# Will this change to a Trainium2 kernel pass its check?

The kernel runs 4 model parts in a row (moonenc, mixerb, ret350, qwenmoe) on the 8 cores of one Trainium2 chip. It is written with Tile and Bass and kept as a source tree under src/, which a build step joins into one file. The check builds it, runs it in the instruction-level simulator with the race detector on, and compares the outputs with a reference. The source before the change passes.

## The change

~~~diff
--- a/src/qwenmoe/attention.py
+++ b/src/qwenmoe/attention.py
@@ -1,44 +1,71 @@
 from src.common import vectors
 from src.common.base import ACT, ALU, AX, BF16, F32
 from src.qwenmoe.config import HEADS, TOKENS
-BLOCKS = ((0, 0), (1, 0), (1, 1))
-def scores(k, h):
-    nc, qT, kT = k.nc, k.buf("qw.qT"), k.buf("qw.kT")
-    rows = slice(64 * h, 64 * (h + 1))
-    ps = k.bank(3 + h, (128, 2, TOKENS), F32)
-    for j in range(2):
-        n, own = 128 * (j + 1), slice(128 * j, 128 * (j + 1))
+TURNS = ((0, 0), (1, 0), (1, 1))
+TILES = [(h, j) for h in range(HEADS) for j in range(2)]
+NAMES = ("scored", "topped", "lit", "scaled", "turned", "copied0", "copied1", "mixed", "out")
+class Attention:
+    def __init__(self, k):
+        self.k, self.nc = k, k.nc
+        self.qT, self.kT, self.v, self.top, self.sum, self.p, self.pT, self.mixT = (k.buf("qw." + n) for n in ("qT", "kT", "v", "max", "sum", "p", "pT", "mixT"))
+        self.ident, self.mask = k.buf("ident"), k.buf("qw.mask")
+        self.scores, self.flat, self.out = ([k.bank(b + h, s, d) for h in range(HEADS)] for b, s, d in ((3, (128, 2, TOKENS), F32), (5, (128, 3, 128), BF16), (0, (128, TOKENS), F32)))
+        self.sem = {n: k.signal("qwen_" + n) for n in NAMES}
+    def done(self):
+        lists = {
+            ("scored", 4): [self.qT, self.kT, self.mask],
+            ("topped", 4): self.scores,
+            ("lit", 4): [*self.scores, self.top],
+            ("scaled", 4): [self.p, self.sum],
+            ("turned", 2): [self.p, self.ident],
+            ("copied0", 1): [self.flat[0], self.pT],
+            ("copied1", 1): [self.flat[1], self.pT],
+            ("mixed", 2): [self.v, self.pT],
+            ("out", 2): [*self.out, self.mixT, self.k.buf("columns")],
+        }
+        return {(self.sem[n], count): [t[:] for t in tiles] for (n, count), tiles in lists.items()}
+    def score(self, i, h, j):
+        nc, ps, n, own = self.nc, self.scores[h], 128 * (j + 1), slice(128 * j, 128 * (j + 1))
+        rows = slice(64 * h, 64 * (h + 1))
         for s in range(2):
-            nc.tensor.matmul(ps[:, j, 0:n], lhsT=qT[rows, s, own], rhs=kT[rows, s, 0:n], start=s == 0, stop=False, skip_group_check=True)
-        nc.tensor.matmul(ps[:, j, own], lhsT=k.buf("ident")[:], rhs=k.buf("qw.mask")[:], start=False, stop=True, skip_group_check=True)
-        nc.vector.tensor_reduce(k.buf("qw.max")[:, h, j : j + 1], ps[:, j, 0:n], axis=AX.X, op=ALU.max, negate=True)
-    return ps
-def weights(k, h, ps):
-    nc, p, total = k.nc, k.buf("qw.p"), k.buf("qw.sum")
-    for j in range(2):
-        n = 128 * (j + 1)
-        nc.scalar.activation(p[:, h, j, 0:n], ps[:, j, 0:n], ACT.Exp, bias=k.buf("qw.max")[:, h, j : j + 1], accum_out=total[:, h, j : j + 1])
-    nc.vector.reciprocal(total[:, h, :], total[:, h, :])
-    for j in range(2):
-        n = 128 * (j + 1)
-        nc.vector.tensor_scalar(p[:, h, j, 0:n], p[:, h, j, 0:n], total[:, h, j : j + 1], None, op0=ALU.mult)
-def mixed(k, h):
-    nc, p, pT, v = k.nc, k.buf("qw.p"), k.buf("qw.pT"), k.buf("qw.v")
-    ps = k.bank(5 + h, (128, 3, 128), BF16)
-    for b, (j, i) in enumerate(BLOCKS):
-        nc.tensor.transpose(ps[:, b, :], p[:, h, j, 128 * i : 128 * (i + 1)], k.buf("ident")[:])
-    nc.vector.tensor_copy(pT[:, h], ps[:])
-    out = k.bank(h, (128, TOKENS), F32)
-    cols = slice(128 * h, 128 * (h + 1))
-    nc.tensor.matmul(out[:], lhsT=v[:, 0, cols], rhs=pT[:, h, 0:2].rearrange("p b t -> p (b t)"), start=True, stop=False, skip_group_check=True)
-    nc.tensor.matmul(out[:, 128:], lhsT=v[:, 1, cols], rhs=pT[:, h, 2], start=False, stop=True, skip_group_check=True)
-    nc.scalar.activation(k.buf("qw.mixT")[:, h], out[:], ACT.Identity, bias=vectors.columns(k, "qwenmoe_b_v")[:, h : h + 1])
+            nc.tensor.matmul(ps[:, j, 0:n], lhsT=self.qT[rows, s, own], rhs=self.kT[rows, s, 0:n], start=s == 0, stop=False, skip_group_check=True)
+        nc.tensor.matmul(ps[:, j, own], lhsT=self.ident[:], rhs=self.mask[:], start=False, stop=True, skip_group_check=True).then_inc(self.sem["scored"], 1)
+        nc.vector.wait_ge(self.sem["scored"], i + 1)
+        nc.vector.tensor_reduce(self.top[:, h, j : j + 1], ps[:, j, 0:n], axis=AX.X, op=ALU.max, negate=True).then_inc(self.sem["topped"], 1)
+        nc.scalar.wait_ge(self.sem["topped"], i + 1)
+        nc.scalar.activation(self.p[:, h, j, 0:n], ps[:, j, 0:n], ACT.Exp, bias=self.top[:, h, j : j + 1], accum_out=self.sum[:, h, j : j + 1]).then_inc(self.sem["lit"], 1)
+    def scale(self, h):
+        nc = self.nc
+        nc.vector.wait_ge(self.sem["lit"], 2 * (h + 1))
+        nc.vector.reciprocal(self.sum[:, h, :], self.sum[:, h, :])
+        for j in range(2):
+            p = self.p[:, h, j, 0 : 128 * (j + 1)]
+            nc.vector.tensor_scalar(p, p, self.sum[:, h, j : j + 1], None, op0=ALU.mult).then_inc(self.sem["scaled"], 1)
+    def turn(self, h):
+        nc = self.nc
+        nc.tensor.wait_ge(self.sem["scaled"], 2 * (h + 1))
+        for b, (j, i) in enumerate(TURNS):
+            last = nc.tensor.transpose(self.flat[h][:, b, :], self.p[:, h, j, 128 * i : 128 * (i + 1)], self.ident[:])
+        last.then_inc(self.sem["turned"], 1)
+        engine, copy = ((nc.scalar, nc.scalar.copy), (nc.vector, nc.vector.tensor_copy))[h]
+        engine.wait_ge(self.sem["turned"], h + 1)
+        copy(self.pT[:, h], self.flat[h][:]).then_inc(self.sem[f"copied{h}"], 1)
+    def mix(self, h):
+        nc, out, cols = self.nc, self.out[h], slice(128 * h, 128 * (h + 1))
+        nc.tensor.wait_ge(self.sem[f"copied{h}"], 1)
+        nc.tensor.matmul(out[:], lhsT=self.v[:, 0, cols], rhs=self.pT[:, h, 0:2].rearrange("p b t -> p (b t)"), start=True, stop=False, skip_group_check=True)
+        nc.tensor.matmul(out[:, 128:], lhsT=self.v[:, 1, cols], rhs=self.pT[:, h, 2], start=False, stop=True, skip_group_check=True).then_inc(self.sem["mixed"], 1)
+        nc.scalar.wait_ge(self.sem["mixed"], h + 1)
+        bias = vectors.columns(self.k, "qwenmoe_b_v")[:, h : h + 1]
+        nc.scalar.activation(self.mixT[:, h], out[:], ACT.Identity, bias=bias).then_inc(self.sem["out"], 1)
 def emit(k):
-    ps = [scores(k, h) for h in range(HEADS)]
-    for h in range(HEADS):
-        weights(k, h, ps[h])
-    for h in range(HEADS):
-        mixed(k, h)
+    a = Attention(k)
+    with k.tc.tile_critical(name="qwen_attention", done=a.done()):
+        for i, (h, j) in enumerate(TILES):
+            a.score(i, h, j)
+        for step in (a.scale, a.turn, a.mix):
+            for h in range(HEADS):
+                step(h)
     flat = lambda n: k.buf(n)[:].rearrange("p h t -> p (h t)")
     k.exchange.gather(k.buf("qw.mixall")[:].rearrange("p r h t -> p r (h t)"), flat("qw.mixT"), "R p f -> S p R f")
 
--- a/src/ret350/retention.py
+++ b/src/ret350/retention.py
@@ -1,28 +1,39 @@
 from src.common.base import ALU, F32
 from src.common.kernel import LOG_EXP
-from src.common.matmul import accumulate
 from src.ret350.config import BLOCKS, HALF, KSCALE, TOKENS
+ORDER = (2, 3, 0, 1)
+OUT = ((2, ORDER[:2]), (3, ORDER[:2]), (0, ORDER), (1, ORDER))
+NAMES = ("fed", "faded", "mixed", "measured", "copied")
+def halves(t):
+    return t.rearrange("p (m u h) -> p u m h", u=2, h=2)
 def emit(k):
     nc = k.nc
-    qT, kT, v, pT, mix, stats = (k.buf("rt." + n) for n in ("qT", "kT", "v", "pT", "mix", "stats"))
-    parts = lambda t: t.rearrange("p (m u h) -> p u m h", u=2, h=2)
-    for u in (2, 3, 0, 1):
-        ps, fade = k.bank(u, (128, TOKENS), F32), k.buf("rt.fade")[:, u % 2, :]
-        own = slice(u, None, BLOCKS)
-        if u >= 2:
-            accumulate(nc, ps[:], [(kT[:, s, own], qT[:, s, :]) for s in range(2)])
-            nc.vector.scalar_tensor_tensor(pT[:, u, :], ps[:], KSCALE, fade, op0=ALU.mult, op1=ALU.mult)
-        else:
-            half = ps[:, 0 : TOKENS // 2]
-            accumulate(nc, half, [(kT[:, s, own], parts(qT[:, s, :])[:, 0]) for s in range(2)])
-            nc.vector.scalar_tensor_tensor(parts(pT[:, u, :])[:, 0], half.rearrange("p (m h) -> p m h", h=2), KSCALE, parts(fade)[:, 1], op0=ALU.mult, op1=ALU.mult)
+    qT, kT, v, pT, mix, stats, fade = (k.buf("rt." + n) for n in ("qT", "kT", "v", "pT", "mix", "stats", "fade"))
+    scores = {u: k.bank(u, (128, TOKENS), F32) for u in ORDER}
+    out = [k.bank(4 + u, (128, HALF), F32) for u in range(BLOCKS)]
+    fed, faded, mixed, measured, copied = (k.signal("ret_" + n) for n in NAMES)
+    done = {(fed, BLOCKS): [qT, kT], (faded, BLOCKS): [fade, *scores.values()], (mixed, BLOCKS): [pT, v], (measured, BLOCKS): [stats, *out], (copied, BLOCKS): [mix, *out]}
+    with k.tc.tile_critical(name="retention", done={key: [t[:] for t in tiles] for key, tiles in done.items()}):
+        for i, u in enumerate(ORDER):
+            for s in range(2):
+                q = qT[:, s, :] if u >= 2 else halves(qT[:, s, :])[:, 0]
+                ps = scores[u][:] if u >= 2 else scores[u][:, 0 : TOKENS // 2]
+                last = nc.tensor.matmul(ps, lhsT=kT[:, s, u::BLOCKS], rhs=q, start=s == 0, stop=s == 1)
+            last.then_inc(fed, 1)
+            nc.vector.wait_ge(fed, i + 1)
+            table = fade[:, u % 2, :]
+            args = (pT[:, u, :], ps, table) if u >= 2 else (halves(pT[:, u, :])[:, 0], ps.rearrange("p (m h) -> p m h", h=2), halves(table)[:, 1])
+            nc.vector.scalar_tensor_tensor(args[0], args[1], KSCALE, args[2], op0=ALU.mult, op1=ALU.mult).then_inc(faded, 1)
+        for i, (block, seen) in enumerate(OUT):
+            nc.tensor.wait_ge(faded, len(seen))
+            for n, u in enumerate(seen):
+                last = nc.tensor.matmul(out[block][:], lhsT=pT[:, u, block::BLOCKS], rhs=v[:, u, :], start=n == 0, stop=n == len(seen) - 1)
+            last.then_inc(mixed, 1)
+            nc.vector.wait_ge(mixed, i + 1)
+            nc.vector.bn_stats(stats[:, block, :], out[block][:]).then_inc(measured, 1)
+            nc.scalar.wait_ge(measured, i + 1)
+            nc.scalar.copy(mix[:, block, :], out[block][:]).then_inc(copied, 1)
     k.table(LOG_EXP)
-    for b, seen in ((1, (2, 3)), (0, (2, 3, 0, 1))):
-        ps = k.bank(4 + b, (128, 2, HALF), F32)
-        for h in range(2):
-            accumulate(nc, ps[:, h, :], [(pT[:, u, 2 * b + h :: BLOCKS], v[:, u, :]) for u in seen])
-            nc.vector.bn_stats(stats[:, 2 * b + h, :], ps[:, h, :])
-        nc.scalar.copy(mix[:, 2 * b : 2 * b + 2, :], ps[:])
     k.exchange.scatter(k.buf("rt.statsall")[:], stats[:], "R (S a) u c -> S (u a) R c")
     k.exchange.scatter(k.buf("rt.mixall")[:], mix[:], "R (S a) u c -> S (u a) R c")
     k.warm(14, 3)
~~~

## Review

Nothing has been printed yet beyond the change itself, which moves the qwenmoe attention and the ret350 retention into tile_critical blocks with hand-set semaphores. Where do tile_critical, signal and bank appear in src/?

~~~text
$ grep -rnE 'tile_critical|def signal|def bank|\.signal\(|alloc_semaphore' src
src/common/arena.py:53:    def bank(self, first, shape, dtype):
src/common/stream.py:35:        self.ring = [tc.alloc_semaphore(f"stream{i}") for i in range(RING)]
src/common/stream.py:48:        with self.tc.tile_critical(name="load_" + names[0].replace(".", "_"), done={(sem, DMA_INC * len(todo)): [self.arena.get(n)[:] for n in names]}) as section:
src/common/mlp.py:20:    fed, summed, lit, over = (k.signal("mlp_" + n) for n in ("fed", "summed", "lit", "over"))
src/common/mlp.py:26:    with k.tc.tile_critical(name="mlp", done=done):
src/common/signals.py:6:            self.known[name] = self.tc.alloc_semaphore(name)
src/common/kernel.py:13:    def bank(self, first, shape, dtype):
src/moonenc/attention.py:14:        self.sem = {n: k.signal("attn_" + n) for n in NAMES}
src/moonenc/attention.py:69:    with k.tc.tile_critical(name="attention", done=a.done()):
~~~

The grep showed bank in arena.py and kernel.py. How does arena.py place the buffers and the PSUM banks?

~~~text
$ cat -n src/common/arena.py | sed -n '1,80p'
1	from dataclasses import dataclass
2	from src.common.base import PSUM, nbytes
3	SBUF_BYTES = 205 * 1024
4	BANK_BYTES = 2048
5	BANKS = 8
6	ALIGN = 64
7	@dataclass(frozen=True)
8	class Buf:
9	    name: str
10	    shape: tuple
11	    dtype: object
12	    first: str
13	    last: str
14	    @property
15	    def size(self):
16	        n = nbytes(self.dtype)
17	        for d in self.shape[1:]:
18	            n *= d
19	        return -(-n // ALIGN) * ALIGN
20	def solve(bufs, stages):
21	    at = {s: i for i, s in enumerate(stages)}
22	    placed, offsets = [], {}
23	    for b in sorted(bufs, key=lambda b: (-b.size, at[b.first])):
24	        assert b.name not in offsets and at[b.first] <= at[b.last], b
25	        taken = sorted((o, o + p.size) for o, p in placed if at[p.first] <= at[b.last] and at[b.first] <= at[p.last])
26	        offset = 0
27	        for low, high in taken:
28	            if offset + b.size <= low:
29	                break
30	            offset = max(offset, high)
31	        placed.append((offset, b))
32	        offsets[b.name] = offset
33	    return offsets, max(o + p.size for o, p in placed)
34	class Arena:
35	    def __init__(self, tc, stack, bufs, stages):
36	        self.bufs = {b.name: b for b in bufs}
37	        self.stages = stages
38	        self.offsets, self.used = solve(bufs, stages)
39	        assert self.used <= SBUF_BYTES, f"the plan needs {self.used} of {SBUF_BYTES} bytes"
40	        self.sbuf = stack.enter_context(tc.tile_pool(name="arena", bufs=1))
41	        self.psum = stack.enter_context(tc.tile_pool(name="banks", bufs=1, space=PSUM))
42	        self.stage = stages[0]
43	        self.live, self.count = {}, 0
44	    def enter(self, stage):
45	        self.stage = stage
46	    def get(self, name):
47	        b, at = self.bufs[name], self.stages.index
48	        assert at(b.first) <= at(self.stage) <= at(b.last), f"{name} used in {self.stage}, planned {b.first}..{b.last}"
49	        if name not in self.live:
50	            tag = name.replace(".", "_")
51	            self.live[name] = self.sbuf.tile(list(b.shape), b.dtype, name=tag, tag=tag, offset=self.offsets[name])
52	        return self.live[name]
53	    def bank(self, first, shape, dtype):
54	        self.count += 1
55	        tag = f"bank{first}_{self.count}"
56	        return self.psum.tile(list(shape), dtype, name=tag, tag=tag, offset=first * BANK_BYTES)
~~~

Open hazards: same-engine reads after writes such as reciprocal before tensor_scalar, and the PSUM banks of both sections. Where does the library define tile_critical?

~~~text
$ grep -rnE 'tile_critical|class .*Critical|same.engine|done_' lib/concourse
(library or docs, not printed)
~~~

The same hazards depend on what the documentation says of manual sections. Which pages in docs/ speak of tile_critical, of its done argument and of order on one engine?

~~~text
$ grep -rnE 'tile_critical|done=|same engine|in order|pipelin' docs
(library or docs, not printed)
~~~

docs/SKILL.md line 168 points to the page programming-models/02-tile.md on critical sections. Which lines of that page treat critical sections and the done argument?

~~~text
$ grep -rnE '[Cc]ritical' docs/trainium-docs/programming-models/02-tile.md
(library or docs, not printed)
~~~

The docs grep pointed to engines/02-vector-engine.md line 355, in a section on consecutive Vector instructions that no wait separates. What do that section and the lines before it say on a small per-partition operand read right after it is written on the same engine?

~~~text
$ cat -n docs/trainium-docs/engines/02-vector-engine.md | sed -n '310,372p'
(library or docs, not printed)
~~~

02-vector-engine.md line 325 reports a measurement on trn2 in the default relaxed ordering mode: a tensor_reduce statistic that the very next vector instruction takes as its per-partition scalar, with no semaphore in between, arrives stale; 02-tile.md line 118 says Tile puts no waits between the instructions of a section's body. What do that page's rules on critical sections say of done and of entry waits?

~~~text
$ cat -n docs/trainium-docs/programming-models/02-tile.md | sed -n '114,178p'
(library or docs, not printed)
~~~

02-tile.md line 169 leaves order inside a section to the kernel. The change's scale step runs reciprocal and then tensor_scalar on nc.vector with no wait between. Which lines of race_detector.pyi decide whether same-engine accesses count as ordered?

~~~text
$ grep -rnE 'engine|pipeline|order|drain' lib/concourse/race_detector.pyi
(library or docs, not printed)
~~~

The pyi grep pointed to race_detector.pyi line 45, where unordered accesses of two engines to one PSUM bank, in the same quadrant of 32 partitions, count even without shared bytes; the score tiles j = 0 and j = 1 share one bank. Which conditions and exemptions does that file give?

~~~text
$ cat -n lib/concourse/race_detector.pyi | sed -n '18,76p'
(library or docs, not printed)
~~~

For the reciprocal and tensor_scalar pair and the shared score bank, which documentation lines say what the race detector reports?

~~~text
$ grep -rnE 'race detector|PSUM bank|same bank|one bank' docs/trainium-docs
(library or docs, not printed)
~~~

race_detector.pyi lines 44 to 49 make it a race when two engines access the same quadrant of one bank unordered, reads included. The grep pointed to memories/02-psum.md line 183 for the rule and its exceptions. Does that section exempt two engines on different columns of one bank?

~~~text
$ cat -n docs/trainium-docs/memories/02-psum.md | sed -n '183,225p'
(library or docs, not printed)
~~~

02-psum.md line 206 gives no column exemption. Shapes decide whether two score tiles share one bank. What values do HEADS, TOKENS, HALF and BLOCKS take in the qwenmoe and ret350 configurations?

~~~text
$ grep -rnE '^(HEADS|TOKENS|HALF|BLOCKS|KSCALE|COLS|HEAD)\b|TOKENS.*=|HEADS.*=' src
src/qwenmoe/config.py:1:TOKENS, ROWS, BLOCKS = 256, 32, 2
src/qwenmoe/config.py:3:HEADS, HEAD = 2, 128
src/qwenmoe/config.py:4:COLS = HEADS * HEAD
src/qwenmoe/attention.py:4:BLOCKS = ((0, 0), (1, 0), (1, 1))
src/mixerb/config.py:1:TOKENS, WIDTH, Y = 640, 768, 416
src/ret350/config.py:1:TOKENS, FIRST, ROWS, BLOCKS = 512, 128, 64, 4
src/ret350/config.py:4:HEADS, DK, DV, HALF = 4, 256, 512, 256
src/ret350/config.py:10:KSCALE = 0.0625
src/ret350/start.py:15:        k.nc.gpsimd.iota(out, pattern=[[2, TOKENS // 4], [-256, 2], [1, 2]], base=256 - h, channel_multiplier=-2)
src/common/tokens.py:4:BLOCKS = ROWS // BLOCK
src/moonenc/config.py:2:TOKENS, WIDTH, HEADS, HEAD = 640, 416, 8, 52
src/moonenc/attention.py:5:HALF = TOKENS // 2
src/moonenc/attention.py:53:        nc.scalar.activation(self.pT[:, j, 384:TOKENS], ps[:, 1, 0:256], ACT.Exp, scale=SCALE).then_inc(self.sem["lit"], 1)
~~~

Config values put score tiles (128, 2, 256) of 4-byte F32 at 2 * 256 * 4 = 2048 bytes, one bank. Of the hazards, the score bank stays unguarded, the reciprocal pair has no wait, and the rest have matching waits or counts.

## Verdict

1. Both stages become tile_critical sections with done; 02-tile.md line 118 says Tile adds no waits between body instructions, and before the change it ordered the accesses to each score bank.
2. Weightiest risk: self.scores[h] is (128, 2, 256) F32, 2 * 256 * 4 = 2048 bytes, so j = 0 and j = 1 share bank 3 + h (arena.py lines 4 and 56). The score method places no wait on the tensor engine: after incrementing scored for j = 0 it writes j = 1, while nc.vector reduces j = 0 and nc.scalar exponentiates it. Also, nc.vector reduces j = 1 without waiting for lit from j = 0. 02-psum.md line 206 and PsumBankConflict count unordered accesses of two engines to one bank and quadrant whatever the bytes. It fires.
3. scale runs reciprocal on sum, then tensor_scalar reading it as pointer operand, with no wait. 02-vector-engine.md line 325 measured a like read, of a tensor_reduce statistic, as stale in the default relaxed ordering mode; a report is likely, but the detector's handling was not read.
4. Retention: each score and out tile has its own bank; fed, faded, mixed and measured order tensor, vector and scalar accesses. Counts of 4 match four increments each. Closed.
5. Semaphores: attention counts match (4, 4, 4, 4, 2, 1, 1, 2, 2). Entry waits come from Tile (02-tile.md line 153). No engine waits on a later increment of its own. Deadlock is unlikely.
6. Outcome: data race in qwen attention.

Forecast: data race.

## The check

~~~text
tile_stack_moonenc_mixerb_ret350_qwenmoe.py: 51 modules, 1414 lines
E   concourse.bass_interp.WorkerRaceCondition: Worker process crashed during simulation: 1 (exit code 1), 2 (exit code 1), 3 (exit code 1), 4 (exit code 1), 5 (exit code 1), 6 (exit code 1), 7 (exit code 1), 8 (exit code 1)
E   Worker 1 raised bass_rust.PsumBankConflict: PSUM bank conflict (core 0): DVE READ(bank3_99_3573) and the earlier PE WRITE(bank3_99_3573) both use PSUM bank 3, partitions 0-31, and nothing orders them: the earlier instruction is PE instruction #2210 and engine DVE is only synchronized with PE instructions through #2207. Two engines may not access one 2048-byte PSUM bank within the same 32-partition quadrant at the same time, reads included and whether or not their bytes overlap (here partitions 0-127 on PE and 0-127 on DVE): the bank is one single-ported RAM per partition and the hardware does not arbitrate. On trn2 the NEFF runs to completion and NRT reports TRAINIUM_NC_ERROR_TYPE_PSUM_COLLISION (NRT_EXEC_COMPLETED_WITH_ERR, code 1004), a colliding read can return corrupted data and a colliding Activation or DVE write is mostly dropped; measured for every pairing of a PE write, an Activation read or write and a DVE read or write in one block, clean across quadrants and across banks. Order the two with a semaphore wait, or put them on different banks. (neuron-cc's scheduler fences
E   Prior Instruction I-3590 :  PE Matmult out=[dt.float32@bank3_99_3573_set+384:[[512, 128], [1, 128]]] in=[dt.bfloat16@qw_mask_2790_set:[[128, 128], [1, 128]], dt.bfloat16@ident_119_set:[[128, 128], [1, 128]]] start_tensor_calc=False stop_tensor_calc=True tile_size=(128, 128) tile_position=(0, 0)  update:S[qwen_scored]++1 layer=timed_kernel/qw.attn
E   Current Instruction I-3585 : DVE TensorReduce wait:S[PE_88]>=688 out=[dt.float32@qw_max_3568_set:[[4, 128], [1, 1]]] in=[dt.float32@bank3_99_3573_set:[[512, 128], [1, 128]]] op=AluOpType.max axis=AxisListType.X negate=True  update:S[qwen_topped]++1 layer=timed_kernel/qw.attn
E   Prior WRITE AP: PhysicalAccessPattern(ap=[[512, 128], [1, 128]], offset=384, dtype=dt.float32, dynamic_ap_info=None, memref='bank3_99_3573', memsetref='bank3_99_3573_set', shape_register=None, bass_ap=None)
E   Current READ AP: PhysicalAccessPattern(ap=[[512, 128], [1, 128]], offset=0, dtype=dt.float32, dynamic_ap_info=None, memref='bank3_99_3573', memsetref='bank3_99_3573_set', shape_register=None, bass_ap=None)
E   Prior Instruction Traceback:
E     File "test_sim_stack_moonenc_mixerb_ret350_qwenmoe.py", line 1161, in test_tile_stack_moonenc_mixerb_ret350_qwenmoe
E       _rtest()
E     File "test_sim_stack_moonenc_mixerb_ret350_qwenmoe.py", line 867, in test_tile_stack_moonenc_mixerb_ret350_qwenmoe
E       _ret = tile_stack_moonenc_mixerb_ret350_qwenmoe_kernel(tc, ins, outs)
E     File "src/main.py:8, in tile_stack_moonenc_mixerb_ret350_qwenmoe_kernel
E       schedule__run(tc, stack, {name: whole(t) for name, t in ins.items()}, [whole(t) for t in outs])
E     File "src/schedule.py:86, in schedule__run
E       step()
E     File "src/schedule.py:73, in <lambda>
E       out["qw.attn"] = [lambda: store(0, 0, 5), lambda: store(1, 0, 5), lambda: store(2, 128, 4), lambda: qwenmoe_attention__emit(k)]
E     File "src/qwenmoe/attention.py:65, in qwenmoe_attention__emit
E       a.score(i, h, j)
E     File "src/qwenmoe/attention.py:32, in score
E       nc.tensor.matmul(ps[:, j, own], lhsT=self.ident[:], rhs=self.mask[:], start=False, stop=True, skip_group_check=True).then_inc(self.sem["scored"], 1)
E   Current Instruction Traceback:
E     File "test_sim_stack_moonenc_mixerb_ret350_qwenmoe.py", line 1161, in test_tile_stack_moonenc_mixerb_ret350_qwenmoe
E       _rtest()
E     File "test_sim_stack_moonenc_mixerb_ret350_qwenmoe.py", line 867, in test_tile_stack_moonenc_mixerb_ret350_qwenmoe
E       _ret = tile_stack_moonenc_mixerb_ret350_qwenmoe_kernel(tc, ins, outs)
E     File "src/main.py:8, in tile_stack_moonenc_mixerb_ret350_qwenmoe_kernel
E       schedule__run(tc, stack, {name: whole(t) for name, t in ins.items()}, [whole(t) for t in outs])
E     File "src/schedule.py:86, in schedule__run
E       step()
E     File "src/schedule.py:73, in <lambda>
E       out["qw.attn"] = [lambda: store(0, 0, 5), lambda: store(1, 0, 5), lambda: store(2, 128, 4), lambda: qwenmoe_attention__emit(k)]
E     File "src/qwenmoe/attention.py:65, in qwenmoe_attention__emit
E       a.score(i, h, j)
E     File "src/qwenmoe/attention.py:34, in score
E       nc.vector.tensor_reduce(self.top[:, h, j : j + 1], ps[:, j, 0:n], axis=common_base__AX.X, op=common_base__ALU.max, negate=True).then_inc(self.sem["topped"], 1)
E   (The other workers' errors are in this exception's `raised`, and on stderr.)
1 failed
~~~

## Finding the cause

The output bears out the forecast: PsumBankConflict on bank 3, the mask matmul of j = 1 against the reduce of j = 0. Its cause needs four separate banks or waits. Still open is the reciprocal pair on nc.vector; which lib lines say how unsynchronised accesses of one engine are treated?

~~~text
$ grep -rnE '[Ss]ame.engine.*(RAW|race|order|hazard|wait|sem)|self.?wait|(RAW|read.after.write).*[Ss]ame.engine|pipelined engine' lib/concourse
(library or docs, not printed)
~~~

Moving two score tiles to other banks asks which banks are free in this stage. Which lines of src/ name bank numbers for the helpers norms, hand_over and vectors, whose bank is a parameter?

~~~text
$ grep -rnE 'hand_over\.|norms\.|vectors\.make|residual\(' src
src/qwenmoe/norm.py:15:def residual(k):
src/schedule.py:38:        vectors.make(k, 5)
src/schedule.py:67:    out["rt.qkvg"] = [lambda: qkvg.emit(k), lambda: hand_over.tokens_first(k, k.buf("y1")[:], k.buf("y1T")[:], 6, nc.scalar.copy)]
src/schedule.py:72:    out["qw.qkv"] = [lambda: hand_over.tokens_first(k, k.buf("y2")[:], k.buf("y2T")[:], 3, nc.scalar.copy), lambda: qwen_qkv.emit(k), lambda: qwen_norm.residual(k), lambda: send(2)]
~~~

The page 04-gpsimd-engine.md line 145 mentions a detector report on an unwaited pair. Does that passage cover one engine reading what it wrote, and does it speak of the vector engine?

~~~text
$ cat -n docs/trainium-docs/engines/04-gpsimd-engine.md | sed -n '136,150p'
(library or docs, not printed)
~~~

The patch must match the changed file exactly. How do lines 1 to 71 of the changed src/qwenmoe/attention.py read, with the score tiles, the done lists and the scale step?

~~~text
$ cat -n src/qwenmoe/attention.py | sed -n '1,72p'
1	from src.common import vectors
2	from src.common.base import ACT, ALU, AX, BF16, F32
3	from src.qwenmoe.config import HEADS, TOKENS
4	TURNS = ((0, 0), (1, 0), (1, 1))
5	TILES = [(h, j) for h in range(HEADS) for j in range(2)]
6	NAMES = ("scored", "topped", "lit", "scaled", "turned", "copied0", "copied1", "mixed", "out")
7	class Attention:
8	    def __init__(self, k):
9	        self.k, self.nc = k, k.nc
10	        self.qT, self.kT, self.v, self.top, self.sum, self.p, self.pT, self.mixT = (k.buf("qw." + n) for n in ("qT", "kT", "v", "max", "sum", "p", "pT", "mixT"))
11	        self.ident, self.mask = k.buf("ident"), k.buf("qw.mask")
12	        self.scores, self.flat, self.out = ([k.bank(b + h, s, d) for h in range(HEADS)] for b, s, d in ((3, (128, 2, TOKENS), F32), (5, (128, 3, 128), BF16), (0, (128, TOKENS), F32)))
13	        self.sem = {n: k.signal("qwen_" + n) for n in NAMES}
14	    def done(self):
15	        lists = {
16	            ("scored", 4): [self.qT, self.kT, self.mask],
17	            ("topped", 4): self.scores,
18	            ("lit", 4): [*self.scores, self.top],
19	            ("scaled", 4): [self.p, self.sum],
20	            ("turned", 2): [self.p, self.ident],
21	            ("copied0", 1): [self.flat[0], self.pT],
22	            ("copied1", 1): [self.flat[1], self.pT],
23	            ("mixed", 2): [self.v, self.pT],
24	            ("out", 2): [*self.out, self.mixT, self.k.buf("columns")],
25	        }
26	        return {(self.sem[n], count): [t[:] for t in tiles] for (n, count), tiles in lists.items()}
27	    def score(self, i, h, j):
28	        nc, ps, n, own = self.nc, self.scores[h], 128 * (j + 1), slice(128 * j, 128 * (j + 1))
29	        rows = slice(64 * h, 64 * (h + 1))
30	        for s in range(2):
31	            nc.tensor.matmul(ps[:, j, 0:n], lhsT=self.qT[rows, s, own], rhs=self.kT[rows, s, 0:n], start=s == 0, stop=False, skip_group_check=True)
32	        nc.tensor.matmul(ps[:, j, own], lhsT=self.ident[:], rhs=self.mask[:], start=False, stop=True, skip_group_check=True).then_inc(self.sem["scored"], 1)
33	        nc.vector.wait_ge(self.sem["scored"], i + 1)
34	        nc.vector.tensor_reduce(self.top[:, h, j : j + 1], ps[:, j, 0:n], axis=AX.X, op=ALU.max, negate=True).then_inc(self.sem["topped"], 1)
35	        nc.scalar.wait_ge(self.sem["topped"], i + 1)
36	        nc.scalar.activation(self.p[:, h, j, 0:n], ps[:, j, 0:n], ACT.Exp, bias=self.top[:, h, j : j + 1], accum_out=self.sum[:, h, j : j + 1]).then_inc(self.sem["lit"], 1)
37	    def scale(self, h):
38	        nc = self.nc
39	        nc.vector.wait_ge(self.sem["lit"], 2 * (h + 1))
40	        nc.vector.reciprocal(self.sum[:, h, :], self.sum[:, h, :])
41	        for j in range(2):
42	            p = self.p[:, h, j, 0 : 128 * (j + 1)]
43	            nc.vector.tensor_scalar(p, p, self.sum[:, h, j : j + 1], None, op0=ALU.mult).then_inc(self.sem["scaled"], 1)
44	    def turn(self, h):
45	        nc = self.nc
46	        nc.tensor.wait_ge(self.sem["scaled"], 2 * (h + 1))
47	        for b, (j, i) in enumerate(TURNS):
48	            last = nc.tensor.transpose(self.flat[h][:, b, :], self.p[:, h, j, 128 * i : 128 * (i + 1)], self.ident[:])
49	        last.then_inc(self.sem["turned"], 1)
50	        engine, copy = ((nc.scalar, nc.scalar.copy), (nc.vector, nc.vector.tensor_copy))[h]
51	        engine.wait_ge(self.sem["turned"], h + 1)
52	        copy(self.pT[:, h], self.flat[h][:]).then_inc(self.sem[f"copied{h}"], 1)
53	    def mix(self, h):
54	        nc, out, cols = self.nc, self.out[h], slice(128 * h, 128 * (h + 1))
55	        nc.tensor.wait_ge(self.sem[f"copied{h}"], 1)
56	        nc.tensor.matmul(out[:], lhsT=self.v[:, 0, cols], rhs=self.pT[:, h, 0:2].rearrange("p b t -> p (b t)"), start=True, stop=False, skip_group_check=True)
57	        nc.tensor.matmul(out[:, 128:], lhsT=self.v[:, 1, cols], rhs=self.pT[:, h, 2], start=False, stop=True, skip_group_check=True).then_inc(self.sem["mixed"], 1)
58	        nc.scalar.wait_ge(self.sem["mixed"], h + 1)
59	        bias = vectors.columns(self.k, "qwenmoe_b_v")[:, h : h + 1]
60	        nc.scalar.activation(self.mixT[:, h], out[:], ACT.Identity, bias=bias).then_inc(self.sem["out"], 1)
61	def emit(k):
62	    a = Attention(k)
63	    with k.tc.tile_critical(name="qwen_attention", done=a.done()):
64	        for i, (h, j) in enumerate(TILES):
65	            a.score(i, h, j)
66	        for step in (a.scale, a.turn, a.mix):
67	            for h in range(HEADS):
68	                step(h)
69	    flat = lambda n: k.buf(n)[:].rearrange("p h t -> p (h t)")
70	    k.exchange.gather(k.buf("qw.mixall")[:].rearrange("p r h t -> p r (h t)"), flat("qw.mixT"), "R p f -> S p R f")
~~~

The lib grep and the GpSimd passage did not show how the detector treats one vector instruction reading what the last one wrote; that pair stays open. The printed file confirms that line 12 gives two score tiles one bank. Does a bank for each of the four tiles remove the conflict?

The message names PSUM bank 3: the DVE TensorReduce of score tile h = 0, j = 0 (line 34) and the PE mask matmul of j = 1 at offset 384 (line 32), with nothing ordering them. Line 12 of the change makes each scores bank (128, 2, TOKENS) F32, 2 * 256 * 4 = 2048 bytes, so both j share it. In score, nc.tensor has no wait; after incrementing scored for i = 0 it goes on to i = 1 while nc.vector reduces i = 0. Likewise nc.vector at i = 1 waits for scored and not for lit of i = 0. Before the change, outside a section, Tile ordered these accesses; between the instructions of the tile_critical body at line 63 it does not. A bank for each tile keeps the chain scored, topped, lit as its order and leaves the tensor engine free to run ahead.

~~~diff
--- a/src/qwenmoe/attention.py
+++ b/src/qwenmoe/attention.py
@@ -9,7 +9,8 @@
         self.k, self.nc = k, k.nc
         self.qT, self.kT, self.v, self.top, self.sum, self.p, self.pT, self.mixT = (k.buf("qw." + n) for n in ("qT", "kT", "v", "max", "sum", "p", "pT", "mixT"))
         self.ident, self.mask = k.buf("ident"), k.buf("qw.mask")
-        self.scores, self.flat, self.out = ([k.bank(b + h, s, d) for h in range(HEADS)] for b, s, d in ((3, (128, 2, TOKENS), F32), (5, (128, 3, 128), BF16), (0, (128, TOKENS), F32)))
+        self.scores = [k.bank(b, (128, TOKENS), F32) for b in (3, 4, 7, 2)]
+        self.flat, self.out = ([k.bank(b + h, s, d) for h in range(HEADS)] for b, s, d in ((5, (128, 3, 128), BF16), (0, (128, TOKENS), F32)))
         self.sem = {n: k.signal("qwen_" + n) for n in NAMES}
     def done(self):
         lists = {
@@ -25,15 +26,15 @@
         }
         return {(self.sem[n], count): [t[:] for t in tiles] for (n, count), tiles in lists.items()}
     def score(self, i, h, j):
-        nc, ps, n, own = self.nc, self.scores[h], 128 * (j + 1), slice(128 * j, 128 * (j + 1))
+        nc, ps, n, own = self.nc, self.scores[i], 128 * (j + 1), slice(128 * j, 128 * (j + 1))
         rows = slice(64 * h, 64 * (h + 1))
         for s in range(2):
-            nc.tensor.matmul(ps[:, j, 0:n], lhsT=self.qT[rows, s, own], rhs=self.kT[rows, s, 0:n], start=s == 0, stop=False, skip_group_check=True)
-        nc.tensor.matmul(ps[:, j, own], lhsT=self.ident[:], rhs=self.mask[:], start=False, stop=True, skip_group_check=True).then_inc(self.sem["scored"], 1)
+            nc.tensor.matmul(ps[:, 0:n], lhsT=self.qT[rows, s, own], rhs=self.kT[rows, s, 0:n], start=s == 0, stop=False, skip_group_check=True)
+        nc.tensor.matmul(ps[:, own], lhsT=self.ident[:], rhs=self.mask[:], start=False, stop=True, skip_group_check=True).then_inc(self.sem["scored"], 1)
         nc.vector.wait_ge(self.sem["scored"], i + 1)
-        nc.vector.tensor_reduce(self.top[:, h, j : j + 1], ps[:, j, 0:n], axis=AX.X, op=ALU.max, negate=True).then_inc(self.sem["topped"], 1)
+        nc.vector.tensor_reduce(self.top[:, h, j : j + 1], ps[:, 0:n], axis=AX.X, op=ALU.max, negate=True).then_inc(self.sem["topped"], 1)
         nc.scalar.wait_ge(self.sem["topped"], i + 1)
-        nc.scalar.activation(self.p[:, h, j, 0:n], ps[:, j, 0:n], ACT.Exp, bias=self.top[:, h, j : j + 1], accum_out=self.sum[:, h, j : j + 1]).then_inc(self.sem["lit"], 1)
+        nc.scalar.activation(self.p[:, h, j, 0:n], ps[:, 0:n], ACT.Exp, bias=self.top[:, h, j : j + 1], accum_out=self.sum[:, h, j : j + 1]).then_inc(self.sem["lit"], 1)
     def scale(self, h):
         nc = self.nc
         nc.vector.wait_ge(self.sem["lit"], 2 * (h + 1))
~~~

The bank conflict on the score tiles disappears, since banks 3, 4, 7 and 2 each hold one tile. The check likely passes; the open risk is a report on sum, which tensor_scalar reads right after reciprocal on nc.vector without a wait.

~~~text
tile_stack_moonenc_mixerb_ret350_qwenmoe.py: 51 modules, 1415 lines
E   concourse.bass_interp.WorkerRaceCondition: Worker process crashed during simulation: 1 (exit code 1), 2 (exit code 1), 3 (exit code 1), 4 (exit code 1), 5 (exit code 1), 6 (exit code 1), 7 (exit code 1), 8 (exit code 1)
E   Worker 1 raised bass_rust.RaceCondition: Single-core race (core 0)
E   READ(qw_sum_3569) without proper synchronization with prior op WRITE(qw_sum_3569) which is DVE instruction #164, but this READ is only synchronized with DVE instructions through #161.
E   Prior Instruction I-3612 : DVE Reciprocal wait:S[qwen_lit]>=2 out=[dt.float32@qw_sum_3569_set:[[4, 128], [1, 2]]] in=[dt.float32@qw_sum_3569_set:[[4, 128], [1, 2]]]  layer=timed_kernel/qw.attn
E   Current Instruction I-3613 : DVE TensorScalarPtr out=[dt.bfloat16@qw_p_3570_set:[[1024, 128], [1, 128]]] in=[dt.bfloat16@qw_p_3570_set:[[1024, 128], [1, 128]], dt.float32@qw_sum_3569_set:[[4, 128], [1, 1]]] op0=AluOpType.mult reverse0=False op1=AluOpType.bypass reverse1=False apply_transpose=False is_tensor_scalar_addr=False is_scalar_tensor_tensor=False is_tensor_tensor_scan=False negate_second_output=False  update:S[qwen_scaled]++1 layer=timed_kernel/qw.attn
E   Prior WRITE AP: PhysicalAccessPattern(ap=[[4, 128], [1, 2]], offset=0, dtype=dt.float32, dynamic_ap_info=None, memref='qw_sum_3569', memsetref='qw_sum_3569_set', shape_register=None, bass_ap=None)
E   Current READ AP: PhysicalAccessPattern(ap=[[4, 128], [1, 1]], offset=0, dtype=dt.float32, dynamic_ap_info=None, memref='qw_sum_3569', memsetref='qw_sum_3569_set', shape_register=None, bass_ap=None)
E   Shadow view of prior WRITE:2122
E   Shadow view of current READ:2115
E   Prior Instruction Traceback:
E     File "test_sim_stack_moonenc_mixerb_ret350_qwenmoe.py", line 1161, in test_tile_stack_moonenc_mixerb_ret350_qwenmoe
E       _rtest()
E     File "test_sim_stack_moonenc_mixerb_ret350_qwenmoe.py", line 867, in test_tile_stack_moonenc_mixerb_ret350_qwenmoe
E       _ret = tile_stack_moonenc_mixerb_ret350_qwenmoe_kernel(tc, ins, outs)
E     File "src/main.py:8, in tile_stack_moonenc_mixerb_ret350_qwenmoe_kernel
E       schedule__run(tc, stack, {name: whole(t) for name, t in ins.items()}, [whole(t) for t in outs])
E     File "src/schedule.py:86, in schedule__run
E       step()
E     File "src/schedule.py:73, in <lambda>
E       out["qw.attn"] = [lambda: store(0, 0, 5), lambda: store(1, 0, 5), lambda: store(2, 128, 4), lambda: qwenmoe_attention__emit(k)]
E     File "src/qwenmoe/attention.py:69, in qwenmoe_attention__emit
E       step(h)
E     File "src/qwenmoe/attention.py:41, in scale
E       nc.vector.reciprocal(self.sum[:, h, :], self.sum[:, h, :])
E   Current Instruction Traceback:
E     File "test_sim_stack_moonenc_mixerb_ret350_qwenmoe.py", line 1161, in test_tile_stack_moonenc_mixerb_ret350_qwenmoe
E       _rtest()
E     File "test_sim_stack_moonenc_mixerb_ret350_qwenmoe.py", line 867, in test_tile_stack_moonenc_mixerb_ret350_qwenmoe
E       _ret = tile_stack_moonenc_mixerb_ret350_qwenmoe_kernel(tc, ins, outs)
E     File "src/main.py:8, in tile_stack_moonenc_mixerb_ret350_qwenmoe_kernel
E       schedule__run(tc, stack, {name: whole(t) for name, t in ins.items()}, [whole(t) for t in outs])
E     File "src/schedule.py:86, in schedule__run
E       step()
E     File "src/schedule.py:73, in <lambda>
E       out["qw.attn"] = [lambda: store(0, 0, 5), lambda: store(1, 0, 5), lambda: store(2, 128, 4), lambda: qwenmoe_attention__emit(k)]
E     File "src/qwenmoe/attention.py:69, in qwenmoe_attention__emit
E       step(h)
E     File "src/qwenmoe/attention.py:44, in scale
E       nc.vector.tensor_scalar(p, p, self.sum[:, h, j : j + 1], None, op0=common_base__ALU.mult).then_inc(self.sem["scaled"], 1)
E   caused by RuntimeError: in instruction I-3613: OpDebugInfo(OpDebugInfoData { op_name: None, tensorizer_id: None, filename: Some("tile_stack_moonenc_mixerb_ret350_qwenmoe.py"), lineno: Some(913), bass_funcname: Some("qwenmoe_attention__Attention.scale"), kernel_name: Some("test_tile_stack_moonenc_mixerb_ret350_qwenmoe:timed_kernel/qw.attn"), 
E   (The other workers' errors are in this exception's `raised`, and on stderr.)
1 failed
~~~

The four banks removed the bank report: the run reached scale and raised a RaceCondition on qw_sum between DVE Reciprocal and the TensorScalarPtr behind it. That answers the point left open: the detector counted this unwaited read on one engine. Does a semaphore between the two let the check pass?

The message names qw_sum: the TensorScalarPtr of scale (line 44, the first of the j loop for h = 0) reads it, and DVE instruction 164, the Reciprocal at line 41, wrote it; the read is synchronised with DVE instructions only through 161. Between the instructions of the tile_critical body Tile adds no waits, not even within one engine, and the change put none between reciprocal and tensor_scalar, where ordinary Tile code got one for the data edge. The wait on lit at line 40 covers the scalar engine's accumulation, not the reciprocal. A semaphore that reciprocal increments, one per head, and that nc.vector awaits at h + 1 orders the pair. It is listed in done at its total of 2, one increment for each of HEADS = 2, with no tiles, because scaled already covers sum.

~~~diff
--- a/src/qwenmoe/attention.py
+++ b/src/qwenmoe/attention.py
@@ -3,7 +3,7 @@
 from src.qwenmoe.config import HEADS, TOKENS
 TURNS = ((0, 0), (1, 0), (1, 1))
 TILES = [(h, j) for h in range(HEADS) for j in range(2)]
-NAMES = ("scored", "topped", "lit", "scaled", "turned", "copied0", "copied1", "mixed", "out")
+NAMES = ("scored", "topped", "lit", "inverted", "scaled", "turned", "copied0", "copied1", "mixed", "out")
 class Attention:
     def __init__(self, k):
         self.k, self.nc = k, k.nc
@@ -17,6 +17,7 @@
             ("scored", 4): [self.qT, self.kT, self.mask],
             ("topped", 4): self.scores,
             ("lit", 4): [*self.scores, self.top],
+            ("inverted", 2): [],
             ("scaled", 4): [self.p, self.sum],
             ("turned", 2): [self.p, self.ident],
             ("copied0", 1): [self.flat[0], self.pT],
@@ -38,7 +39,8 @@
     def scale(self, h):
         nc = self.nc
         nc.vector.wait_ge(self.sem["lit"], 2 * (h + 1))
-        nc.vector.reciprocal(self.sum[:, h, :], self.sum[:, h, :])
+        nc.vector.reciprocal(self.sum[:, h, :], self.sum[:, h, :]).then_inc(self.sem["inverted"], 1)
+        nc.vector.wait_ge(self.sem["inverted"], h + 1)
         for j in range(2):
             p = self.p[:, h, j, 0 : 128 * (j + 1)]
             nc.vector.tensor_scalar(p, p, self.sum[:, h, j : j + 1], None, op0=ALU.mult).then_inc(self.sem["scaled"], 1)
~~~

The report on qw_sum disappears, because each tensor_scalar then runs behind a wait that its head's reciprocal satisfies. The check likely passes; the rest of the attention section and the comparison of outputs with the reference remain unseen.

~~~text
tile_stack_moonenc_mixerb_ret350_qwenmoe.py: 51 modules, 1417 lines
Relative error of output 0 in the simulator: 4.237e-03
Relative error of output 1 in the simulator: 5.106e-03
Relative error of output 2 in the simulator: 7.607e-03
Relative error of output 3 in the simulator: 8.337e-03
1 passed
~~~

The fix was run again with one part left out at a time (lines of the changed kernel):
- src/qwenmoe/attention.py:6: needed; without it: E   KeyError: 'inverted'
- src/qwenmoe/attention.py:12: needed; without it: E   IndexError: slice (Some(0), Some(128), None) for dimension 1 is out of range [0, 2] for [128, 2, 256]
- src/qwenmoe/attention.py:19: not needed, the check passes without it.
- src/qwenmoe/attention.py:28: needed; without it: E   concourse._compat.FailWithoutRetryException: tile_critical(done=...) section critical_3581_qwen_attention (traced at src/qwenmoe/attention.py:65): no instruction of the body reads or writes bank7_
- src/qwenmoe/attention.py:31: needed; without it: E   IndexError: too many indices for AP: access pattern is 2-dimensional, but 3 were indexed
- src/qwenmoe/attention.py:34: needed; without it: E   IndexError: too many indices for AP: access pattern is 2-dimensional, but 3 were indexed
- src/qwenmoe/attention.py:36: needed; without it: E   IndexError: too many indices for AP: access pattern is 2-dimensional, but 3 were indexed
- src/qwenmoe/attention.py:40: needed; without it: E   concourse.bass_interp.WorkerRaceCondition: Worker process crashed during simulation: 1 (exit code 1), 2 (exit code 1), 3 (exit code 1), 4 (exit code 1), 5 (exit code 1), 6 (exit code 1), 7 (exit c

What is left of the fix, which passes:

~~~diff
--- a/src/qwenmoe/attention.py
+++ b/src/qwenmoe/attention.py
@@ -3,13 +3,14 @@
 from src.qwenmoe.config import HEADS, TOKENS
 TURNS = ((0, 0), (1, 0), (1, 1))
 TILES = [(h, j) for h in range(HEADS) for j in range(2)]
-NAMES = ("scored", "topped", "lit", "scaled", "turned", "copied0", "copied1", "mixed", "out")
+NAMES = ("scored", "topped", "lit", "inverted", "scaled", "turned", "copied0", "copied1", "mixed", "out")
 class Attention:
     def __init__(self, k):
         self.k, self.nc = k, k.nc
         self.qT, self.kT, self.v, self.top, self.sum, self.p, self.pT, self.mixT = (k.buf("qw." + n) for n in ("qT", "kT", "v", "max", "sum", "p", "pT", "mixT"))
         self.ident, self.mask = k.buf("ident"), k.buf("qw.mask")
-        self.scores, self.flat, self.out = ([k.bank(b + h, s, d) for h in range(HEADS)] for b, s, d in ((3, (128, 2, TOKENS), F32), (5, (128, 3, 128), BF16), (0, (128, TOKENS), F32)))
+        self.scores = [k.bank(b, (128, TOKENS), F32) for b in (3, 4, 7, 2)]
+        self.flat, self.out = ([k.bank(b + h, s, d) for h in range(HEADS)] for b, s, d in ((5, (128, 3, 128), BF16), (0, (128, TOKENS), F32)))
         self.sem = {n: k.signal("qwen_" + n) for n in NAMES}
     def done(self):
         lists = {
@@ -25,19 +26,20 @@
         }
         return {(self.sem[n], count): [t[:] for t in tiles] for (n, count), tiles in lists.items()}
     def score(self, i, h, j):
-        nc, ps, n, own = self.nc, self.scores[h], 128 * (j + 1), slice(128 * j, 128 * (j + 1))
+        nc, ps, n, own = self.nc, self.scores[i], 128 * (j + 1), slice(128 * j, 128 * (j + 1))
         rows = slice(64 * h, 64 * (h + 1))
         for s in range(2):
-            nc.tensor.matmul(ps[:, j, 0:n], lhsT=self.qT[rows, s, own], rhs=self.kT[rows, s, 0:n], start=s == 0, stop=False, skip_group_check=True)
-        nc.tensor.matmul(ps[:, j, own], lhsT=self.ident[:], rhs=self.mask[:], start=False, stop=True, skip_group_check=True).then_inc(self.sem["scored"], 1)
+            nc.tensor.matmul(ps[:, 0:n], lhsT=self.qT[rows, s, own], rhs=self.kT[rows, s, 0:n], start=s == 0, stop=False, skip_group_check=True)
+        nc.tensor.matmul(ps[:, own], lhsT=self.ident[:], rhs=self.mask[:], start=False, stop=True, skip_group_check=True).then_inc(self.sem["scored"], 1)
         nc.vector.wait_ge(self.sem["scored"], i + 1)
-        nc.vector.tensor_reduce(self.top[:, h, j : j + 1], ps[:, j, 0:n], axis=AX.X, op=ALU.max, negate=True).then_inc(self.sem["topped"], 1)
+        nc.vector.tensor_reduce(self.top[:, h, j : j + 1], ps[:, 0:n], axis=AX.X, op=ALU.max, negate=True).then_inc(self.sem["topped"], 1)
         nc.scalar.wait_ge(self.sem["topped"], i + 1)
-        nc.scalar.activation(self.p[:, h, j, 0:n], ps[:, j, 0:n], ACT.Exp, bias=self.top[:, h, j : j + 1], accum_out=self.sum[:, h, j : j + 1]).then_inc(self.sem["lit"], 1)
+        nc.scalar.activation(self.p[:, h, j, 0:n], ps[:, 0:n], ACT.Exp, bias=self.top[:, h, j : j + 1], accum_out=self.sum[:, h, j : j + 1]).then_inc(self.sem["lit"], 1)
     def scale(self, h):
         nc = self.nc
         nc.vector.wait_ge(self.sem["lit"], 2 * (h + 1))
-        nc.vector.reciprocal(self.sum[:, h, :], self.sum[:, h, :])
+        nc.vector.reciprocal(self.sum[:, h, :], self.sum[:, h, :]).then_inc(self.sem["inverted"], 1)
+        nc.vector.wait_ge(self.sem["inverted"], h + 1)
         for j in range(2):
             p = self.p[:, h, j, 0 : 128 * (j + 1)]
             nc.vector.tensor_scalar(p, p, self.sum[:, h, j : j + 1], None, op0=ALU.mult).then_inc(self.sem["scaled"], 1)
~~~

## Why

In src/qwenmoe/attention.py both score tiles of a head already shared a bank; the change moved them into the qwen_attention section. After qwen_scored was incremented for j = 0, no wait ordered the tensor engine's j = 1 matmuls against the vector engine's reduce of j = 0, and the first run raised PsumBankConflict on bank 3. With a bank per score tile, the second run raised RaceCondition on qw_sum instead.

The first try slipped by leaving reciprocal and tensor_scalar without a wait: the detector counted that read although both run on the vector engine. With qwen_inverted incremented and awaited between them the check passed; without these two it raised WorkerRaceCondition.

Both unwaited pairs failed inside qwen_attention, which held with separate score banks and a wait after reciprocal.

Read before the verdict: src/common/arena.py:1-80, docs/trainium-docs/engines/02-vector-engine.md:310-372, docs/trainium-docs/programming-models/02-tile.md:114-178, lib/concourse/race_detector.pyi:18-76, docs/trainium-docs/memories/02-psum.md:183-225.
